# Will this change to a Trainium2 kernel pass its check?

The kernel runs 3 model parts in a row (tinyllama, hgrn, minicpm2) on the 8 cores of one Trainium2 chip. It is written with Tile and Bass and kept as a source tree under src/, which a build step joins into one file. The check builds it, runs it in the instruction-level simulator with the race detector on, and compares the outputs with a reference. The source before the change passes.

## The change

~~~diff
--- a/src/hgrn/mlp.py
+++ b/src/hgrn/mlp.py
@@ -4,19 +4,22 @@
 from src.hgrn.config import D, KT, OWNERS
 def row(cx, whole):
     return norm.gathered_row(cx, cx["sums_allxg2" + whole.name][:OWNERS], whole.groups, D, "row4", (7,), whole.name)
-def up(cx, part, whole, ring, early=False):
+def up(cx, part, whole, ring, early=0):
     x = cx["xg2_all" + whole.name]
     tokens = within(part, whole)
     hid = cx.tile("hid2", [128, 4, part.n], BF16, part.name)
     ktiles = [(k, x[:, k // 2, (k % 2) * whole.n + tokens.start : (k % 2) * whole.n + tokens.stop]) for k in range(KT)]
+    waiting = []
     for i in range(4):
         ps = cx.bank([128, 2, part.n], F32, ring)
         for side, at in enumerate((i * 128, 512 + i * 128)):
             last = matmul.accumulate(cx, [(ps[:, side], lambda k, at=at: cx.stream.ktile("wgu2", k, "wgu2_rest")[:, at : at + 128])], ktiles)
-        if early and i == 0:
-            yield last
-        glu.gated_pair(cx, ps[:], cx["row4" + whole.name][:, tokens], hid[:, i, :])
-        yield
+        waiting.append((i, ps))
+        if i >= early:
+            for j, ps in waiting:
+                glu.gated_pair(cx, ps[:], cx["row4" + whole.name][:, tokens], hid[:, j, :])
+            waiting = []
+        yield last
 def down(cx, part, ring):
     nc, hid, n = cx.nc, cx["hid2" + part.name], part.n
     out = cx.tile("part2", [128, 8, 2, n], BF16, part.name)
--- a/src/minicpm2/mlp.py
+++ b/src/minicpm2/mlp.py
@@ -8,8 +8,8 @@
     gate, lift = (cx.bank([SEQS, HIDDEN], F32, (n,)) for n in (4, 5))
     for k in range(KT):
         for ps, at in ((gate, 0), (lift, HIDDEN)):
-            nc.tensor.matmul(ps[:], lhsT=h[:, k // 2, k % 2, :], rhs=cx.stream.ktile("wgu3", k)[:, at : at + HIDDEN], start=k == 0, stop=k == KT - 1)
-        yield
+            last = nc.tensor.matmul(ps[:], lhsT=h[:, k // 2, k % 2, :], rhs=cx.stream.ktile("wgu3", k)[:, at : at + HIDDEN], start=k == 0, stop=k == KT - 1)
+        yield last
     side, hid = cx.tile("side3", [SEQS, HIDDEN], BF16), cx.tile("hid3", [SEQS, HIDDEN], BF16)
     nc.scalar.activation(out=side[:], in_=gate[:], func=ACT.Silu, scale=scale[:])
     nc.vector.scalar_tensor_tensor(out=hid[:], in0=lift[:], scalar=scale[:], in1=side[:], op0=ALU.mult, op1=ALU.mult)
--- a/src/schedule.py
+++ b/src/schedule.py
@@ -88,7 +88,7 @@
     cx.spare = (2, 3)
     some(turning, 6)
     go(projected)
-    summed, up, scale = finish1.reduce(cx, B, 6), mlp2.up(cx, A, A, (0, 1, 4, 5), early=True), mlp2.row(cx, A)
+    summed, up, scale = finish1.reduce(cx, B, 6), mlp2.up(cx, A, A, (0, 1, 4, 5), early=1), mlp2.row(cx, A)
     some(summed, 1)
     some(scale, 1)
     some(up, 1)
@@ -104,7 +104,6 @@
     some(up, 2)
     projected, down = project2.run(cx, TAIL, B, 6), mlp2.down(cx, A, ANY)
     some(projected, 2)
-    some(up, 1)
     go(projected, sent, up, finish1.store(cx, A, 5))
     tail = mlp2.few(cx, TAIL, TAIL, mlp2.row(cx, TAIL), (0, 1))
     cx.stream.hold(some(tail, 1))
@@ -114,23 +113,24 @@
     some(projected, 1)
     return projected, down
 def minicpm2(cx, projected, down):
-    body = (unit for stage in (mlp2.up(cx, BODY, BODY, (4, 5, 6), early=True), mlp2.down(cx, BODY, (4, 5, 6))) for unit in stage)
+    body = (unit for stage in (mlp2.up(cx, BODY, BODY, (4, 5, 6), early=2), mlp2.down(cx, BODY, (4, 5, 6))) for unit in stage)
     scale, asking, scored = mlp2.row(cx, BODY), qkv3.run(cx), scores.run(cx)
     go(projected)
     cx.stream.hold(some(asking, 1))
-    cx.stream.feed("wgu3", "wd3")
+    cx.stream.feed("wgu3")
     go(down, finish1.store(cx, B, 2), asking)
     some(scored, 1)
     some(scale, 1)
-    some(body, 1)
-    go(scale)
-    some(body, 1)
-    go(scored, mix.run(cx))
-    some(body, 5)
+    some(body, 2)
+    go(scale, scored, mix.run(cx))
+    some(body, 2)
     go(project3.run(cx))
     go(body, finish2.reduce(cx, A, A, 1), finish2.store(cx, A, 2))
     matmul.keep_warm(cx, 1024, 3)
-    go(mlp3.up(cx), mlp3.down(cx))
+    raised = mlp3.up(cx)
+    cx.stream.hold(some(raised, 1))
+    cx.stream.feed("wd3")
+    go(raised, mlp3.down(cx))
     last = finish3.run(cx)
     some(last, 1)
     go(finish2.reduce(cx, BODY, BODY, 3), finish2.store(cx, B, 2), last)
~~~

## Review

The diff changes mlp2.up's early argument, moves calls in src/schedule.py and splits the feed of wgu3 and wd3. This read opens src/schedule.py from its top to see how some, go, hold and feed are used there: in what order does the source before the change drive these generators?

~~~text
$ cat -n src/schedule.py | sed -n '1,80p'
1	from concourse import bass, mybir
2	from src.common import arena, consts, matmul, vectors
3	from src.common.chunks import A, B, BODY, TAIL
4	from src.common.ctx import BF16, F32, Ctx
5	from src.common.exchange import Exchange
6	from src.common.stream import Stream
7	from src.common.weave import run as go, some
8	from src.tinyllama import plan as p1, inputs, qkv as qkv1, attention, project as project1, mlp as mlp1, finish as finish1
9	from src.hgrn import plan as p2, gates, scan, project as project2, mlp as mlp2, finish as finish2
10	from src.minicpm2 import plan as p3, cache, qkv as qkv3, scores, mix, project as project3, mlp as mlp3, finish as finish3
11	LOADS = p1.LOADS + p2.LOADS + p3.LOADS
12	BUFFERS = consts.BUFFERS + p1.BUFFERS + p2.BUFFERS + p3.BUFFERS + [b for load in LOADS for b in load.buffers()]
13	EXCHANGES = p1.EXCHANGES | p2.EXCHANGES | p3.EXCHANGES
14	GROUPS = (
15	    ("mixA", "mixB", "xg1A", "xg1B", "xg1 sums A", "xg1 sums B"),
16	    ("part1A", "y0gA", "y0g sums A"),
17	    ("zA", "part1B", "xg2A", "xg2 sums A", "y0gB", "y0g sums B"),
18	    ("zT", "xg2T", "xg2 sums T", "zD", "y0A", "part2T", "x3", "xg2D", "xg2 sums D", "part2A", "y0B"),
19	    ("m", "x4", "part2D", "y1A", "y2", "y1B"),
20	)
21	ORDERED = {getattr(mybir.EngineType, e) for e in ("PE", "Activation", "DVE", "Pool", "SP")}
22	ANY = tuple(range(7))
23	def run(tc, ins, outs):
24	    places = arena.solve(BUFFERS)
25	    with tc.tile_pool(name="arena", bufs=1) as sbuf, tc.psum_pool(name="banks", bufs=1) as psum:
26	        cx = Ctx(tc, dict(ins), outs, sbuf, psum, places)
27	        owned = bass.ds((cx.pid % 6) * 256, 256)
28	        for name in ("hgrn_w_o", "minicpm2_w_o"):
29	            cx.ins[name + "_own"] = cx.ins[name][:, owned]
30	        cx.stream = Stream(cx, LOADS)
31	        with tc.manual_schedule(engines=ORDERED):
32	            start(cx)
33	            minicpm2(cx, *hgrn(cx, tinyllama(cx)))
34	            cx.exchange.finish()
35	def start(cx):
36	    consts.warm(cx)
37	    consts.identity(cx, "ident", BF16)
38	    consts.identity(cx, "ident32", F32)
39	    inputs.load_angles(cx)
40	    inputs.load(cx)
41	    cx.stream.feed("wo1")
42	    cx.stream.feed("wgu1", count=10)
43	    inputs.load_own(cx)
44	    vectors.load(cx)
45	    cx.stream.feed("wgu1")
46	    cx.exchange = Exchange(cx, [[(name, EXCHANGES[name]) for name in group] for group in GROUPS])
47	def tinyllama(cx):
48	    qkv1.run(cx)
49	    consts.build(cx)
50	    attention.run(cx, {1: lambda: attention.send(cx, A), 2: lambda: attention.send(cx, B)})
51	    vectors.turn(cx)
52	    gates.prepare(cx)
53	    p1.join_ends(cx)
54	    first, second = project1.run(cx, A, 0), project1.run(cx, B, 1)
55	    some(first, 1)
56	    some(second, 1)
57	    go(first, second)
58	    up, scale = mlp1.up_by_rows(cx, A), mlp1.row(cx, A)
59	    cx.stream.hold(some(up, 1))
60	    cx.stream.feed("wd1", "wg2", "wp2", "wgu2", "k_past")
61	    some(up, 6)
62	    some(scale, 1)
63	    some(up, 3)
64	    go(scale)
65	    some(up, 4)
66	    scale, down = mlp1.row(cx, B), mlp1.down(cx, A, ANY)
67	    some(scale, 1)
68	    go(up)
69	    up = mlp1.up(cx, B, early=True)
70	    some(up, 1)
71	    go(scale)
72	    some(up, 2)
73	    go(down)
74	    return up
75	def hgrn(cx, up):
76	    summed = finish1.reduce(cx, A, 6)
77	    some(up, 2)
78	    some(summed, 1)
79	    some(up, 1)
80	    go(summed)
~~~

Lines 1 to 80 show that one ordered program drives the stages through some and go, that arena.solve places the buffers, and that hold takes what some returns. From the diff's hunks in src/schedule.py, this read takes the remaining lines: what order of mlp2.up, scores, mix and the feeds did hgrn and minicpm2 have before the change?

~~~text
$ cat -n src/schedule.py | sed -n '80,140p'
80	    go(summed)
81	    go(up)
82	    cx.stream.feed("wgu2_rest")
83	    p2.join_ends(cx)
84	    go(gates.run(cx, A, (0, 1, 2, 3, 4)), scan.run(cx, A, [A]))
85	    down, projected = mlp1.down(cx, B, ANY), project2.run(cx, A, A, 6)
86	    go(down)
87	    turning = cache.turn(cx, lambda: cx.spare)
88	    cx.spare = (2, 3)
89	    some(turning, 6)
90	    go(projected)
91	    summed, up, scale = finish1.reduce(cx, B, 6), mlp2.up(cx, A, A, (0, 1, 4, 5), early=True), mlp2.row(cx, A)
92	    some(summed, 1)
93	    some(scale, 1)
94	    some(up, 1)
95	    go(summed, scale)
96	    some(up, 1)
97	    gated = gates.run(cx, B, (0, 1, 2, 3, 4))
98	    cx.stream.hold(some(gated, 1))
99	    cx.stream.feed("wd2", "wq3")
100	    go(gated)
101	    sent = scan.run(cx, B, [TAIL, BODY])
102	    some(sent, 1)
103	    qkv3.prepare(cx)
104	    some(up, 2)
105	    projected, down = project2.run(cx, TAIL, B, 6), mlp2.down(cx, A, ANY)
106	    some(projected, 2)
107	    some(up, 1)
108	    go(projected, sent, up, finish1.store(cx, A, 5))
109	    tail = mlp2.few(cx, TAIL, TAIL, mlp2.row(cx, TAIL), (0, 1))
110	    cx.stream.hold(some(tail, 1))
111	    cx.stream.feed("v_past", "wp3")
112	    go(tail, turning, finish2.reduce(cx, TAIL, TAIL, 6))
113	    projected = project2.run(cx, BODY, B, 5)
114	    some(projected, 1)
115	    return projected, down
116	def minicpm2(cx, projected, down):
117	    body = (unit for stage in (mlp2.up(cx, BODY, BODY, (4, 5, 6), early=True), mlp2.down(cx, BODY, (4, 5, 6))) for unit in stage)
118	    scale, asking, scored = mlp2.row(cx, BODY), qkv3.run(cx), scores.run(cx)
119	    go(projected)
120	    cx.stream.hold(some(asking, 1))
121	    cx.stream.feed("wgu3", "wd3")
122	    go(down, finish1.store(cx, B, 2), asking)
123	    some(scored, 1)
124	    some(scale, 1)
125	    some(body, 1)
126	    go(scale)
127	    some(body, 1)
128	    go(scored, mix.run(cx))
129	    some(body, 5)
130	    go(project3.run(cx))
131	    go(body, finish2.reduce(cx, A, A, 1), finish2.store(cx, A, 2))
132	    matmul.keep_warm(cx, 1024, 3)
133	    go(mlp3.up(cx), mlp3.down(cx))
134	    last = finish3.run(cx)
135	    some(last, 1)
136	    go(finish2.reduce(cx, BODY, BODY, 3), finish2.store(cx, B, 2), last)
~~~

Lines 116 to 131 show that gate 0 of body was emitted ahead of go(scored, mix.run). By the diff, two ungated banks of ring (4, 5, 6) now stay open across it. This grep from cx.bank in the diff lists bank calls: which stages ask for banks, and from which rings?

~~~text
$ grep -rnE '\bbank\(|def bank|banks\.|pending' src
src/minicpm2/mix.py:7:    ps = cx.bank([128, BLOCKS, ROWS], BF16, (4,))
src/minicpm2/mix.py:12:    new = cx.bank([SEQS, ROWS], BF16, (5,))
src/minicpm2/mix.py:18:    out = cx.bank([128, 6, 64], F32, (6,))
src/minicpm2/mix.py:32:    ps = cx.bank([64, 6, 128], BF16, (0,))
src/minicpm2/mlp.py:8:    gate, lift = (cx.bank([SEQS, HIDDEN], F32, (n,)) for n in (4, 5))
src/minicpm2/mlp.py:16:    ps = cx.bank([120, 4, SEQS], BF16, (6,))
src/minicpm2/mlp.py:23:    ps = cx.bank([128, 384], F32, (0,))
src/minicpm2/project.py:8:    banks = [cx.bank([128, SEQS], F32, (1 + m,)) for m in range(2)]
src/minicpm2/finish.py:9:    ps = cx.bank([128, 384], F32, (1,))
src/minicpm2/cache.py:9:        ps = cx.bank([128, BLOCKS * 128], BF16, ring())
src/minicpm2/scores.py:6:    ps = cx.bank([ROWS, 1024], F32, (2,))
src/minicpm2/qkv.py:27:    ps = cx.bank([SEQS, 320], F32, (0,))
src/minicpm2/qkv.py:49:    ps = cx.bank([64, 4, SEQS], BF16, (1,))
src/common/norm.py:24:    ps = cx.bank([128, n * rows], F32, ring)
src/common/norm.py:34:    ps = cx.bank([rows, groups], F32, ring)
src/common/norm.py:44:    ps = cx.bank([rows, groups], F32, ring)
src/common/ctx.py:25:    def bank(self, shape, dtype, ring):
src/common/vectors.py:24:    ps = cx.bank([128, COUNT], BF16, (7,))
src/common/matmul.py:10:    ps = cx.bank([128, 512], F32, (bank,))
src/common/residual.py:7:    ps = cx.bank([128, n], F32, ring)
src/common/residual.py:20:    ps = cx.bank([1, n], F32, (7,))
src/common/residual.py:31:        ps = cx.bank([rows, 256], BF16, ring)
src/tinyllama/inputs.py:31:        ps = cx.bank([128, 384], BF16, (2, 3))
src/tinyllama/inputs.py:43:        ps = cx.bank([128, 4, 128], BF16, (0, 1))
src/tinyllama/mlp.py:21:    banks = [cx.bank([128, 2, n], F32, (i,)) for i in range(6)]
src/tinyllama/mlp.py:37:        ps = cx.bank([128, 2, n], F32, (6, 0, 1, 2, 3, 4, 5))
src/tinyllama/mlp.py:48:        ps = cx.bank([128, 2, n], F32, ring)
src/tinyllama/project.py:6:    ps = cx.bank([128, 2, n], F32, (bank,))
src/tinyllama/attention.py:9:    cx.live["mix_banks"] = [cx.bank([128, 384], F32, (4 + pair,)) for pair in range(HEADS // 2)]
src/tinyllama/attention.py:30:    banks = [cx.bank([128, keys], F32, (0, 1, 6)) for _ in range(2)]
src/tinyllama/attention.py:43:    ps = cx.bank([128, t + 1, 128], BF16, (2, 3))
src/tinyllama/qkv.py:11:    banks = [cx.bank([128, 384], F32, (b,)) for b in BANKS]
src/tinyllama/qkv.py:39:    ps = cx.bank([128, 64], BF16, (7,))
src/tinyllama/qkv.py:45:    swapped = cx.bank([128, m, width], F32, (7,))
src/hgrn/gates.py:14:        ps[name] = cx.bank([128, n], F32, (bank,))
src/hgrn/mlp.py:13:        ps = cx.bank([128, 2, part.n], F32, ring)
src/hgrn/mlp.py:25:        ps = cx.bank([128, 2, n], F32, ring)
src/hgrn/mlp.py:39:    ps = cx.bank([128, 2, 4, n], F32, (banks[0],))
src/hgrn/mlp.py:54:    ps = cx.bank([128, OWNERS, 2, n], F32, (banks[1],))
src/hgrn/project.py:8:    ps = cx.bank([128, 2, n], F32, (bank,))
~~~

The diff's line go(scale, scored, mix.run(cx)) puts into one call three stages that two calls named before, with a unit of body between them. The import in src/schedule.py line 7 leads to src/common/weave.py. This read asks: in what turn does run step its stages, and what does some return?

~~~text
$ cat -n src/common/weave.py | sed -n '1,40p'
1	def run(*stages):
2	    for stage in stages:
3	        for _ in stage:
4	            pass
5	def some(stage, units):
6	    out = None
7	    for _ in range(units):
8	        out = next(stage, None)
9	    return out
~~~

The grep shows that mix.py asks for banks 4, 5 and 6 at lines 7, 12 and 18, and weave.py lines 1 to 4 show that run finishes each stage before the next. Body's two open tiles lie in that same ring. From the bank definition at src/common/ctx.py line 25: which bank does a ring give, and what frees it?

~~~text
$ cat -n src/common/ctx.py | sed -n '1,60p'
1	from concourse import mybir
2	BF16, F32, I32 = mybir.dt.bfloat16, mybir.dt.float32, mybir.dt.int32
3	ALU, ACT = mybir.AluOpType, mybir.ActivationFunctionType
4	BANK = 2048
5	class Ctx:
6	    def __init__(self, tc, ins, outs, sbuf, psum, places):
7	        self.tc, self.nc, self.ins, self.outs = tc, tc.nc, ins, outs
8	        self.sbuf, self.psum, self.places = sbuf, psum, places
9	        self.live, self.turns = {}, {}
10	        self.pid = self.nc.sync.partition_id()
11	    def tile(self, name, shape, dtype, chunk=""):
12	        place = name + chunk if name + chunk in self.places else name
13	        offset, step, slots = self.places[place]
14	        turn = self.turns.get(place, 0)
15	        self.turns[place] = turn + 1
16	        size = 2 if dtype == BF16 else 4
17	        for n in shape[1:]:
18	            size *= n
19	        assert size <= step, f"{name}: {size} bytes in a buffer of {step}"
20	        t = self.sbuf.tile(list(shape), dtype, offset=offset + (turn % slots) * step, name=f"{name}{turn}")
21	        self.live[name + chunk] = t
22	        return t
23	    def __getitem__(self, name):
24	        return self.live[name]
25	    def bank(self, shape, dtype, ring):
26	        turn = self.turns.get(ring, 0)
27	        self.turns[ring] = turn + 1
28	        return self.psum.tile(list(shape), dtype, offset=ring[turn % len(ring)] * BANK, name=f"bank{ring[turn % len(ring)]}")
~~~

The bank grep puts mix.py lines 7, 12 and 18 on banks 4, 5 and 6, while body's gates 0 and 1 now come after go(scale, scored, mix.run(cx)). This read asks: which instructions of mix write those banks, and on which engines do they stand ahead of body's later matmuls and gates?

~~~text
$ cat -n src/minicpm2/mix.py | sed -n '1,50p'
1	from src.common import transpose
2	from src.common.ctx import ALU, BF16, F32
3	from src.minicpm2.config import BLOCKS, ROWS, SEQS
4	from src.minicpm2.plan import past
5	def run(cx):
6	    nc, p, new_v = cx.nc, cx["p3"], cx["new_v"]
7	    ps = cx.bank([128, BLOCKS, ROWS], BF16, (4,))
8	    for k in range(BLOCKS):
9	        transpose.to_bank(cx, ps[:, k, :], [(0, p[:, k * 128 : k * 128 + 128])])
10	    spread = cx.tile("spread3", [ROWS, SEQS], BF16)
11	    nc.vector.tensor_tensor(out=spread[:], in0=cx["own3"][:], in1=p[:, 640:641].to_broadcast([ROWS, SEQS]), op=ALU.mult)
12	    new = cx.bank([SEQS, ROWS], BF16, (5,))
13	    transpose.to_bank(cx, new, [(0, spread[:])])
14	    pT, p_new = cx.tile("pT3", [128, BLOCKS, ROWS], BF16), cx["p_new"]
15	    nc.vector.tensor_copy(pT[:], ps[:])
16	    nc.scalar.copy(p_new[:SEQS], new[:])
17	    yield
18	    out = cx.bank([128, 6, 64], F32, (6,))
19	    nc.vector.memset(out[:], 0.0)
20	    for q in range(6):
21	        for k in range(BLOCKS + 1):
22	            for i in range(4):
23	                b = 4 * q + i
24	                weights, values = (pT[:, k], past(cx, "v_past", b, k)) if k < BLOCKS else (p_new, new_v[:])
25	                nc.tensor.matmul(out[32 * i : 32 * i + 3, q, :], lhsT=weights[:, 3 * b : 3 * b + 3], rhs=values, start=k == 0, stop=k == BLOCKS)
26	    yield
27	    _send(cx, out)
28	def _send(cx, out):
29	    nc = cx.nc
30	    m4 = cx.tile("m4", [128, 6, 64], BF16)
31	    nc.vector.tensor_copy(m4[:], out[:])
32	    ps = cx.bank([64, 6, 128], BF16, (0,))
33	    for q in range(6):
34	        transpose.to_bank(cx, ps[:, q, :], [(0, m4[:, q, :])])
35	    mA, mB = cx.tile("mA", [128, SEQS], BF16), cx.tile("mB", [64, SEQS], BF16)
36	    for g, to in enumerate((mA[0:64], mA[64:128], mB[:])):
37	        src = ps[:].rearrange("p q (i r) -> p q i r", r=32)[:, :, :, g]
38	        nc.vector.tensor_copy(to.rearrange("p (q i) -> p q i", i=4), src)
39	    cx.exchange.send_192("m", cx["m_full"], cx["m_half"], mA[:], mB[:])
~~~

In ctx.py lines 25 to 28 the turn counter is keyed by the ring tuple, and bank places a psum.tile at a fixed offset; mix.py line 7 claims bank 4 and line 12 bank 5. This grep asks which call sites use the tuple (4, 5, 6), so which banks do body's first two turns get?

~~~text
$ grep -rnE '4, 5, 6|range\((4|3), |BANKS|cx\.turns|self\.turns' src
src/schedule.py:117:    body = (unit for stage in (mlp2.up(cx, BODY, BODY, (4, 5, 6), early=True), mlp2.down(cx, BODY, (4, 5, 6))) for unit in stage)
src/common/ctx.py:9:        self.live, self.turns = {}, {}
src/common/ctx.py:14:        turn = self.turns.get(place, 0)
src/common/ctx.py:15:        self.turns[place] = turn + 1
src/common/ctx.py:26:        turn = self.turns.get(ring, 0)
src/common/ctx.py:27:        self.turns[ring] = turn + 1
src/tinyllama/qkv.py:5:BANKS = (4, 5, 6)
src/tinyllama/qkv.py:11:    banks = [cx.bank([128, 384], F32, (b,)) for b in BANKS]
~~~

The ctx.py lines did not show what frees a bank, because they only call psum.tile with an offset. This grep in the docs looks for how a tile pool treats a fixed offset: where does Tile handle a new tile that overlaps a live one, by release, wait or refusal?

~~~text
$ grep -rnE '[Oo]verlap|[Rr]eleas|[Dd]eadlock|offset: *(int|Optional)|offset=' docs
(library or docs, not printed)
~~~

src/schedule.py line 117 is the one line in src/ where the literal tuple 4, 5, 6 stands as a ring, so turn zero likely gives bank 4. The docs grep pointed to docs/trainium-docs/programming-models/02-tile.md line 48 on offsets. This grep on its offset and overlap text asks: what does Tile do when the earlier tile is used later?

~~~text
$ grep -rnE 'later|older tile|earlier tile|[Dd]eadlock|written earlier|Tile offsets|last use|accessed after' docs/trainium-docs/programming-models/02-tile.md
(library or docs, not printed)
~~~

The docs grep pointed to docs/trainium-docs/programming-models/02-tile.md line 48, on tiles placed by hand that may overlap. This read around that line asks: does a tile's first write wait for later uses of an earlier tile on the same bytes?

~~~text
$ cat -n docs/trainium-docs/programming-models/02-tile.md | sed -n '44,76p'
(library or docs, not printed)
~~~

02-tile.md line 48 answers: a tile placed with offset= takes its first write only after the last use of the tiles written before it on the same bytes. This grep for gated_pair from the diff asks: on which engines does the gate read the bank?

~~~text
$ grep -rnE 'nc\.[a-z]+\.|def ' src/common/glu.py
2:def silu_scaled(cx, ps, scale, out):
5:    nc.vector.tensor_tensor(out=pre[:rows], in0=ps, in1=scale, op=ALU.mult)
6:    nc.scalar.activation(out=out, in_=pre[:rows], func=ACT.Silu)
7:def gated_pair(cx, ps, scale, out):
10:    nc.vector.tensor_tensor(out=pre[:], in0=ps, in1=scale.unsqueeze(1).to_broadcast([128, 2, n]), op=ALU.mult)
11:    nc.scalar.activation(out=side[:], in_=pre[:, 0], func=ACT.Silu)
12:    nc.vector.tensor_tensor(out=out, in0=side[:], in1=pre[:, 1], op=ALU.mult)
13:def gated_split(cx, ps, scale, out):
16:    nc.vector.tensor_tensor(out=pre[:], in0=ps[0:64], in1=scale[0:64], op=ALU.mult)
17:    nc.scalar.activation(out=side[:], in_=pre[:], func=ACT.Silu)
18:    nc.vector.tensor_tensor(out=lift[:], in0=ps[64:128], in1=scale[64:128], op=ALU.mult)
19:    nc.vector.tensor_tensor(out=out, in0=side[:], in1=lift[:], op=ALU.mult)
~~~

mix.py lines 9 and 13 write banks 4 and 5 through transpose.to_bank, imported there from src/common; its own DVE copy of ps stands at line 15. This grep in that module asks: on which engine does to_bank write?

~~~text
$ grep -rnE 'nc\.[a-z]+\.|def |tensor\.' src/common/transpose.py
2:def to_bank(cx, ps, blocks, at=0):
6:        cx.nc.tensor.transpose(ps[at : at + m, offset : offset + k], src, cx["ident"][p : p + k, p : p + k])
~~~

The last result showed that to_bank writes its bank with tensor.transpose, and glu.py line 10 showed that gated_pair reads its bank on nc.vector. Both engines stand in ORDERED (src/schedule.py line 21). Does the build find the cycle between mix's transposes on PE and gate 0 on DVE?

## Verdict

1. The change lets mlp2.up for BODY compute slices 0 and 1 without gating: with early=2, gates 0, 1 and 2 come out together in the third unit. some(body, 2) precedes go(scale, scored, mix.run(cx)); the third unit follows it. weave.py lines 1 to 4 finish mix first.
2. Ring (4, 5, 6) stands as a literal on schedule.py line 117 alone; ctx.py lines 26 to 28 give turn zero bank 4 and turn one bank 5. Both tiles stay unread while mix runs.
3. mix.py line 7 claims bank 4 and line 12 bank 5. Tile (02-tile.md line 48) makes a first write wait for the last use of the earlier tile there. Before, gate 0 came out with the second unit, ahead of mix, and slice 1 came after it.
4. Now mix's transposes on PE (transpose.py line 6) wait for gate 0 on DVE (glu.py line 10). Gate 0 stands on DVE behind mix.py line 15, the copy that reads those transposes. manual_schedule keeps PE and DVE in written order (schedule.py lines 21 and 31). The wait closes a cycle, and the build likely reports a deadlock.
5. For part A, the third and fourth slices come out within some(up, 2), ahead of project2 at line 105, so the dropped some(up, 1) loses no work. The feed order of wgu3 and wd3, with its buffers, was not read and stays open; the build likely stops before it matters.

Forecast: deadlock.

## The check

~~~text
tile_stack_tinyllama_hgrn_minicpm2.py: 41 modules, 1426 lines
E   concourse.bass_interp.DeadlockException: Deadlock detected!
E   Tile bank4_3893 (needed by I-3894, InstMatmult from src/common/transpose.py:6) is waiting for a slot of tag 'offset=8192 bytes=2048 bufs=1 align_bytes=32' of pool 'banks' (bufs=1); all of that tag's slots are held by bank4_3838.
E   If the tiles on a line above must be live at the same time, raise bufs= for their tag or give some of them another tag.
E   If tiles on the same bytes must be live at the same time, give one of them other bytes, for example with offset= or a larger ring window.
Core 0 deadlocked waiting for tile slot bank4_3893 (space=PSUM, bytes=262144, tag=Some("offset=8192 bytes=2048 bufs=1 align_bytes=32_banks_98")) in I-3894
(cores stuck: [0]; every core's waits and its program are in check.log)
1 failed
~~~

## Finding the cause

The run confirms the cycle at the build: bank4_3893 of mix's transpose waits for the slot that bank4_3838 holds. This grep in check.log, on that tile and the stuck instructions, asks: which instructions are stuck behind mix's transpose?

~~~text
$ grep -rnE '3838|I-3894|hgrn/mlp|glu\.py|mix\.py' check.log
2:Core 0, ins I-3895, InstMatmult from src/common/transpose.py:6 deadlocked waiting for instruction I-3894, InstMatmult from src/common/transpose.py:6 to start in instruction I-3895
3:Core 0, ins I-3896, InstMatmult from src/common/transpose.py:6 deadlocked waiting for instruction I-3894, InstMatmult from src/common/transpose.py:6 to start in instruction I-3896
5:Core 0, ins I-3897, InstMatmult from src/common/transpose.py:6 deadlocked waiting for instruction I-3894, InstMatmult from src/common/transpose.py:6 to start in instruction I-3897
9:Core 0, ins I-3898, InstMatmult from src/common/transpose.py:6 deadlocked waiting for instruction I-3894, InstMatmult from src/common/transpose.py:6 to start in instruction I-3898
13:Core 0, ins I-3904, InstTensorCopy from src/minicpm2/mix.py:15 deadlocked waiting for instruction I-3897, InstMatmult from src/common/transpose.py:6 to complete in instruction I-3904
14:Core 0, ins I-3904, InstTensorCopy from src/minicpm2/mix.py:15 deadlocked waiting for instruction I-3894, InstMatmult from src/common/transpose.py:6 to complete in instruction I-3904
15:Core 0, ins I-3904, InstTensorCopy from src/minicpm2/mix.py:15 deadlocked waiting for instruction I-3896, InstMatmult from src/common/transpose.py:6 to complete in instruction I-3904
16:Core 0, ins I-3904, InstTensorCopy from src/minicpm2/mix.py:15 deadlocked waiting for instruction I-3898, InstMatmult from src/common/transpose.py:6 to complete in instruction I-3904
17:Core 0, ins I-3904, InstTensorCopy from src/minicpm2/mix.py:15 deadlocked waiting for instruction I-3895, InstMatmult from src/common/transpose.py:6 to complete in instruction I-3904
18:Core 0, ins I-3905, InstTensorCopy from src/minicpm2/mix.py:16 deadlocked waiting for instruction I-3902, InstMatmult from src/common/transpose.py:6 to complete in instruction I-3905
19:Core 0, ins I-3907, InstMemset from src/minicpm2/mix.py:19 deadlocked waiting for instruction I-3904, InstTensorCopy from src/minicpm2/mix.py:15 to start in instruction I-3907
20:Core 0, ins I-3908, InstMatmult from src/minicpm2/mix.py:25 deadlocked waiting for instruction I-3907, InstMemset from src/minicpm2/mix.py:19 to complete in instruction I-3908
21:Core 0, ins I-3908, InstMatmult from src/minicpm2/mix.py:25 deadlocked waiting for instruction I-3904, InstTensorCopy from src/minicpm2/mix.py:15 to complete in instruction I-3908
22:Core 0, ins I-3908, InstMatmult from src/minicpm2/mix.py:25 deadlocked waiting for instruction I-3902, InstMatmult from src/common/transpose.py:6 to start in instruction I-3908
23:Core 0, ins I-3909, InstMatmult from src/minicpm2/mix.py:25 deadlocked waiting for instruction I-3907, InstMemset from src/minicpm2/mix.py:19 to complete in instruction I-3909
24:Core 0, ins I-3909, InstMatmult from src/minicpm2/mix.py:25 deadlocked waiting for instruction I-3904, InstTensorCopy from src/minicpm2/mix.py:15 to complete in instruction I-3909
[cut]
~~~

The message of the check names bank4 as the tile slot in dispute, and mix.py claims banks 4, 5 and 6, then 0. The bank grep puts scores.py on bank 2 at line 6. This read asks: does scores claim or hold another bank?

~~~text
$ cat -n src/minicpm2/scores.py | sed -n '1,50p'
1	from src.common import softmax
2	from src.common.ctx import BF16, F32
3	from src.minicpm2.config import PAIRS, ROWS
4	def run(cx):
5	    nc, kT, qz = cx.nc, cx["kT3"], cx["qz"]
6	    ps = cx.bank([ROWS, 1024], F32, (2,))
7	    for lo, hi in ((0, 512), (512, 641)):
8	        for j in range(PAIRS):
9	            nc.tensor.matmul(ps[:, lo:hi], lhsT=qz[:, 72 * j : 72 * j + 72], rhs=kT[:, j, lo:hi], start=j == 0, stop=j == PAIRS - 1)
10	    p = cx.tile("p3", [ROWS, 642], BF16)
11	    softmax.normalise(cx, p[:, 0:641], softmax.exponents(cx, ps[:, 0:641], p[:, 0:641]))
12	    yield
~~~

The bank grep showed norm.py lines 24, 34 and 44 taking banks from a ring, and the diff shows mlp2.row passing ring (7,). This read asks: does gathered_row, which go(scale) finishes between body's early slices and their gates, claim a bank besides 7?

~~~text
$ cat -n src/common/norm.py | sed -n '1,60p'
1	from concourse import mybir
2	from src.common.ctx import ALU, F32, I32
3	EPS = 1e-6
4	def scale_columns(cx, sums, dim):
5	    nc, shape = cx.nc, list(sums.shape)
6	    mean = cx.tile("tiny", shape, F32)
7	    nc.vector.tensor_scalar(out=mean[:], in0=sums, scalar1=1.0 / dim, scalar2=EPS, op0=ALU.mult, op1=ALU.add)
8	    return rsqrt(cx, mean)
9	def rsqrt(cx, x):
10	    nc, shape = cx.nc, list(x.shape)
11	    guess, y0 = cx.tile("tiny", shape, I32), cx.tile("tiny", shape, I32)
12	    nc.vector.tensor_scalar(out=guess[:], in0=x[:].bitcast(I32), scalar1=1, scalar2=None, op0=ALU.logical_shift_right)
13	    nc.vector.tensor_scalar(out=y0[:], in0=guess[:], scalar1=-1.0, scalar2=float(0x5F1FFFF9), op0=ALU.mult, op1=ALU.add)
14	    y = y0[:].bitcast(F32)
15	    for slope, top in ((0.703952253, 0.703952253 * 2.38924456), (0.5, 1.5)):
16	        square, rest, better = (cx.tile("tiny", shape, F32) for _ in range(3))
17	        nc.vector.tensor_tensor(out=square[:], in0=y, in1=y, op=ALU.mult)
18	        nc.vector.scalar_tensor_tensor(out=rest[:], in0=square[:], scalar=-slope, in1=x[:], op0=ALU.mult, op1=ALU.mult)
19	        nc.vector.scalar_tensor_tensor(out=better[:], in0=rest[:], scalar=top, in1=y, op0=ALU.add, op1=ALU.mult)
20	        y = better[:]
21	    return better
22	def row_broadcast(cx, scale, name, ring, chunk=""):
23	    nc, (rows, n) = cx.nc, scale.shape
24	    ps = cx.bank([128, n * rows], F32, ring)
25	    for i in range(n):
26	        lhsT = scale[:, i : i + 1].to_broadcast([rows, 128])
27	        nc.tensor.matmul(ps[:, i * rows : (i + 1) * rows], lhsT=lhsT, rhs=cx["ident32"][:rows, :rows], start=i == 0, stop=i == n - 1)
28	    out = cx.tile(name, [128, n * rows], F32, chunk)
29	    nc.scalar.copy(out[:], ps[:])
30	    return out
31	def gathered_row(cx, sums, groups, dim, name, ring, chunk):
32	    nc, (senders, tokens) = cx.nc, sums.shape
33	    rows = tokens // groups
34	    ps = cx.bank([rows, groups], F32, ring)
35	    for g in range(groups):
36	        nc.tensor.matmul(ps[:, g : g + 1], lhsT=sums[:, g * rows : (g + 1) * rows], rhs=cx["ones32"][:senders, 0:1], start=g == 0, stop=g == groups - 1)
37	    scale = scale_columns(cx, ps[:], dim)
38	    yield
39	    row_broadcast(cx, scale, name, ring, chunk)
40	    yield
41	def square_sums(cx, squares, groups, out, ring):
42	    nc, m, tokens = cx.nc, squares.shape[1], squares.shape[2]
43	    rows = tokens // groups
44	    ps = cx.bank([rows, groups], F32, ring)
45	    for g in range(groups):
46	        for i in range(m):
47	            nc.tensor.matmul(ps[:, g : g + 1], lhsT=squares[:, i, g * rows : (g + 1) * rows], rhs=cx["ones"][:], start=i == 0, stop=i == m - 1)
48	    nc.vector.tensor_copy(out, ps[:])
49	def total(cx, parts):
50	    out = cx.tile("tiny", [parts.shape[0], parts.shape[2]], F32)
51	    cx.nc.vector.tensor_reduce(out=out[:], in_=parts.rearrange("p r n -> p n r"), axis=mybir.AxisListType.X, op=ALU.add)
52	    return out
~~~

The diff splits feed("wgu3", "wd3") and adds a hold on mlp3.up's first unit, a point left open in the verdict. This read asks: what do feed and hold do with load slots and order?

~~~text
$ cat -n src/common/stream.py | sed -n '1,70p'
1	from concourse import mybir
2	from src.common.ctx import BF16
3	RING = 4
4	class Load:
5	    def __init__(self, name, first, last, pieces):
6	        self.name, self.first, self.last, self.pieces = name, first, last, pieces
7	    def buffers(self):
8	        out = []
9	        for i, (shape, *_) in enumerate(self.pieces):
10	            size = 2
11	            for n in shape[1:]:
12	                size *= n
13	            out.append((f"{self.name}.{i}", size, self.first, self.last))
14	        return out
15	class Stream:
16	    def __init__(self, cx, loads):
17	        self.cx, self.turn, self.gate = cx, 0, None
18	        self.loads = {load.name: load for load in loads}
19	        self.arrived = {load.name: [] for load in loads}
20	        self.ring = [cx.tc.alloc_semaphore(f"weights{i}") for i in range(RING)]
21	    def feed(self, *names, count=None):
22	        for name in names:
23	            todo = self.loads[name].pieces[len(self.arrived[name]) :]
24	            for shape, fill, *prepare in todo[:count]:
25	                self._start(name, shape, fill, *prepare)
26	    def hold(self, instruction):
27	        self.gate = instruction
28	    def _start(self, name, shape, fill, prepare=None):
29	        cx, semaphore = self.cx, self.ring[self.turn % RING]
30	        self.turn += 1
31	        tile = cx.tile(f"{name}.{len(self.arrived[name])}", shape, BF16)
32	        parts = fill(cx.ins, tile)
33	        if prepare is not None:
34	            prepare(cx.nc, tile)
35	        with cx.tc.tile_critical(name="load", done={(semaphore, 16 * len(parts)): [tile]}):
36	            section = cx.tc.active_crit_inst
37	            for dst, src in parts:
38	                cx.nc.sync.dma_start(out=dst, in_=src).then_inc(semaphore, 16)
39	        if self.gate is not None:
40	            how = mybir.DependencyInfo(mybir.DependencyClass.Sync, mybir.DependencyReason.DATA)
41	            cx.tc.add_manual_dep(section, self.gate.ins.name, how, reason="weights held for an exchange")
42	            self.gate = None
43	        self.arrived[name].append(tile)
44	    def ktile(self, name, k, *more):
45	        for tile in [tile for load in (name, *more) for tile in self.arrived[load]]:
46	            if k < tile.shape[1]:
47	                return tile[:, k, :]
48	            k -= tile.shape[1]
49	        raise IndexError((name, k))
50	def by_ktiles(count, columns, chunk, parts):
51	    def piece(k, n):
52	        def fill(ins, t):
53	            out = []
54	            for at, src in parts(ins):
55	                src = src.rearrange("(kt p) n -> p kt n", p=128)[:, k : k + n]
56	                out.append((t[:, :, at : at + src.shape[2]], src))
57	            return out
58	        return [128, n, columns], fill
59	    return [piece(k, min(chunk, count - k)) for k in range(0, count, chunk)]
~~~

check.log shows the copy at mix.py line 15 stuck behind the transposes. norm.py lines 34 and 24 pass on only ring (7,) for the row, feed draws semaphores in turn, and scores.py line 6 spans 4096 bytes, banks 2 and 3. From its softmax call: who reads those banks last, and before mix?

~~~text
$ cat -n src/common/softmax.py | sed -n '1,30p'
1	from concourse import mybir
2	from src.common.ctx import ACT, ALU, F32
3	def exponents(cx, scores, weights):
4	    nc, n = cx.nc, scores.shape[0]
5	    low = cx.tile("tiny", [n, 1], F32)
6	    nc.vector.reduce_max(out=low[:], in_=scores, axis=mybir.AxisListType.X, negate=True)
7	    total = cx.tile("tiny", [n, 1], F32)
8	    nc.scalar.activation(out=weights, in_=scores, func=ACT.Exp, bias=low[:], accum_out=total[:])
9	    return total
10	def normalise(cx, weights, total, engine=None):
11	    nc = cx.nc
12	    inverse = cx.tile("tiny", [total.shape[0], 1], F32)
13	    nc.vector.reciprocal(inverse[:], total[:])
14	    (engine or nc.vector).tensor_scalar(out=weights, in0=weights, scalar1=inverse[:], scalar2=None, op0=ALU.mult)
~~~

scores.py line 6 is the holder of banks 2 and 3, and 1024 F32 columns over BANK 2048 give the two banks. Before mix's transposes could take them, this grep over config asks: what do BLOCKS, ROWS and SEQS amount to, and does mix's first tile fit one 2048-byte bank?

~~~text
$ grep -rnE 'BLOCKS|ROWS|SEQS|PAIRS' src/minicpm2/config.py
2:D, SEQS, PAST, HEAD, GROUP = 1536, 24, 640, 64, 3
4:KT, OWNERS, PAIRS, BLOCKS = 12, 6, 12, 5
6:ROWS = SEQS * GROUP
~~~

softmax.py lines 6 and 8 read the scores banks, and normalise at line 14 scales the same weights before mix transposes them; config gives 5 blocks of 72 rows, so 5 * 72 * 2 = 720 bytes fit one bank of 2048. Do banks 2 and 3 for mix's first two tiles break the cycle?

The message names bank4_3893, the tile of mix's first transpose (I-3894), waiting for the slot that bank4_3838 holds. In minicpm2, some(body, 2) with early=2 in mlp2.up fills banks 4 and 5 with slices 0 and 1, ungated. go(scale, scored, mix.run(cx)) then runs mix, whose lines 7 and 12 claim banks 4 and 5. Gates 0 and 1 come only in the next some(body, 2). On DVE gate 0 stands behind the copy at mix.py line 15; that copy waits for the transposes, and they wait for gate 0. Before the change, gate 0 preceded mix. The early=2 argument, in the reworked mlp2.up, set it off; two units of body stood ahead of mix before the change too. Banks 2 and 3 held scores, whose last readers, the maximum and the exponential, precede the normalised weights that mix transposes.

~~~diff
--- a/src/minicpm2/mix.py
+++ b/src/minicpm2/mix.py
@@ -4,12 +4,12 @@
 from src.minicpm2.plan import past
 def run(cx):
     nc, p, new_v = cx.nc, cx["p3"], cx["new_v"]
-    ps = cx.bank([128, BLOCKS, ROWS], BF16, (4,))
+    ps = cx.bank([128, BLOCKS, ROWS], BF16, (2,))
     for k in range(BLOCKS):
         transpose.to_bank(cx, ps[:, k, :], [(0, p[:, k * 128 : k * 128 + 128])])
     spread = cx.tile("spread3", [ROWS, SEQS], BF16)
     nc.vector.tensor_tensor(out=spread[:], in0=cx["own3"][:], in1=p[:, 640:641].to_broadcast([ROWS, SEQS]), op=ALU.mult)
-    new = cx.bank([SEQS, ROWS], BF16, (5,))
+    new = cx.bank([SEQS, ROWS], BF16, (3,))
     transpose.to_bank(cx, new, [(0, spread[:])])
     pT, p_new = cx.tile("pT3", [128, BLOCKS, ROWS], BF16), cx["p_new"]
     nc.vector.tensor_copy(pT[:], ps[:])
~~~

The build likely orders the kernel: mix's transposes wait for the scores banks, which are free by then, and gates 0 and 1 release banks 4 and 5 after mix. The later feed of wd3 was not traced to its buffers, yet the check likely passes.

~~~text
tile_stack_tinyllama_hgrn_minicpm2.py: 41 modules, 1426 lines
Relative error of output 0 in the simulator: 4.647e-03
Relative error of output 1 in the simulator: 6.338e-03
Relative error of output 2 in the simulator: 6.592e-03
1 passed
~~~

The fix was run again with one part left out at a time (lines of the changed kernel):
- src/minicpm2/mix.py:7: needed; without it: E   concourse.bass_interp.DeadlockException: Deadlock detected!
- src/minicpm2/mix.py:12: needed; without it: E   concourse.bass_interp.DeadlockException: Deadlock detected!

## Why

With early=2, some(body, 2) left slices 0 and 1 of mlp2.up ungated in banks 4 and 5 before mix.run claimed both (src/minicpm2/mix.py lines 7 and 12). The bank 4 transposes on PE waited for gate 0 on DVE, emitted behind mix's copy at line 15, which waited for those transposes; Tile's scheduler stopped the build with bank4_3893 waiting for the slot held by bank4_3838. Moving the two tiles to banks 2 and 3 passed; leaving out either move brought "Deadlock detected!" again, with no tile printed for those runs. In these runs the build failed where mix claimed a bank whose earlier tile was still to be read by a gate emitted after mix, and held where the readers of the earlier tiles in those two banks were emitted before mix's claim.

Read before the verdict: src/schedule.py:1-80, src/schedule.py:80-140, src/common/weave.py:1-40, src/common/ctx.py:1-60, src/minicpm2/mix.py:1-50, docs/trainium-docs/programming-models/02-tile.md:44-76.
